# Will this change to a Trainium2 kernel pass its check?

The kernel runs 3 model parts in a row (glmedge, zamba, falcon3) on the 8 cores of one Trainium2 chip. It is written with Tile and Bass and kept as a source tree under src/, which a build step joins into one file. The check builds it, runs it in the instruction-level simulator with the race detector on, and compares the outputs with a reference. The source before the change passes.

## The change

~~~diff
--- a/src/glmedge/plan.py
+++ b/src/glmedge/plan.py
@@ -14,7 +14,7 @@
 PROBS, PROBS_T, MIXED = Place("temp_b", 6400, 1536, 2), Place("temp_b", 9472, 1536, 2), Place("temp_b", 12544, 512, TILES)
 SILU, HID, HID_T = Place("temp_a", 0, 768, 2), Place("temp_a", 1536, 768, 4), Place("temp_a", 4608, 1536, 2)
 RUN = 4
-AT_ONCE = 8
+AT_ONCE = 4
 class Glmedge:
     def __init__(self, k):
         self.k, self.w = k, k.of(NAME)
--- a/src/schedule.py
+++ b/src/schedule.py
@@ -31,6 +31,7 @@
         else:
             k.vectors.turn()
             loom.weave(wo.attention_out(k, g, 0))
+            k.stream.release(4)
         next(attend)
         next(attend)
         if i < 2:
~~~

## Review

The change sets AT_ONCE in src/glmedge/plan.py from 8 to 4 and adds k.stream.release(4) in src/schedule.py. Which lines of src/ name AT_ONCE, release or stream?

~~~text
$ grep -rnE 'AT_ONCE|release|stream' src
src/schedule.py:42:            k.stream.release(4)
src/schedule.py:56:    k.stream.need("gate and up")
src/schedule.py:57:    k.stream.release(6)
src/schedule.py:58:    loom.stream.wait = 0
src/schedule.py:75:            k.stream.need("values")
src/schedule.py:79:        k.stream.need("down")
src/schedule.py:80:        k.stream.rate = 190.0
src/schedule.py:125:            k.stream.need("out")
src/schedule.py:131:        k.stream.need("gate")
src/schedule.py:147:        k.stream.rate = 240.0
src/common/stream.py:11:        self.ring = [k.tc.alloc_semaphore(f"stream_{n}") for n in range(DEPTH)]
src/common/stream.py:26:            self.k.tc.add_manual_dep(section, self.mark, BEHIND, reason="the stream follows PE")
src/common/stream.py:31:    def release(self, count):
src/common/stream.py:50:            self.k.stream.add(label, tile, piece)
src/common/weave.py:19:        self.clock, self.stream = 0, None
src/common/weave.py:28:            self.stream.pass_time(ns)
src/common/pipeline.py:15:        self.k.stream.mark = section.name
src/common/kernel.py:6:from src.common.stream import Stream
src/common/kernel.py:19:        self.stream = Stream(self)
src/common/kernel.py:21:        self.loom.stream = Side(self.stream.flow(), 1e9)
src/zamba/inproj.py:33:        k.stream.mark = nc.tensor.matmul(z.steps[i], k.exchange.operand(i, n), z.wdt[:, n, :], start=n == 0, stop=n == KT - 1).ins.name
src/zamba/inproj.py:36:        k.stream.mark = nc.tensor.matmul(bank[:, :P], z.wbc[:, n, :], k.exchange.operand(i, n), start=n == 0, stop=n == KT - 1).ins.name
src/zamba/inproj.py:45:            k.stream.mark = k.nc.tensor.matmul(to, w, k.exchange.operand(i, n), start=n == 0, stop=n == KT - 1).ins.name
src/zamba/plan.py:3:from src.common.stream import Weight
src/zamba/plan.py:78:        k, w, add = self.k, self.w, self.k.stream.add
src/glmedge/plan.py:3:from src.common.stream import Weight, in_turn
src/glmedge/plan.py:17:AT_ONCE = 8
src/glmedge/plan.py:36:        load = lambda *args: k.stream.load(*args, run=4096)
src/glmedge/plan.py:61:            k.stream.load(tile, piece)
src/glmedge/plan.py:63:            if n < AT_ONCE:
src/glmedge/plan.py:64:                k.stream.load(tile, piece, run=1024)
src/glmedge/plan.py:66:                k.stream.add("gate and up", tile, piece)
src/glmedge/wo.py:8:        k.stream.mark = nc.tensor.matmul(bank[:, :OWN], mixed, g.wo[n], start=n == 0, stop=n == KT - 1).ins.name
src/glmedge/qkv.py:10:            k.stream.mark = nc.tensor.matmul(bank[:, at], x, w[n], start=first, stop=last, skip_group_check=True).ins.name
src/falcon3/chain.py:15:    k.stream.need("falcon3 qkv")
src/falcon3/chain.py:29:    k.stream.need("falcon3 values")
src/falcon3/chain.py:32:    k.stream.need("falcon3 out")
src/falcon3/plan.py:2:from src.common.stream import Weight
src/falcon3/plan.py:54:            k.stream.add("falcon3 values", tile, *((tile[:, b, :], source[:, b, :]) for b in range(4)))
src/falcon3/keys.py:10:    k.stream.load(raw, *((raw[:, b, :], source[:, b, :]) for b in range(2)))
~~~

Src/glmedge/plan.py lines 63 to 66 load the first AT_ONCE gate and up pieces at once and add the rest to the stream; release is called in src/schedule.py lines 42 and 57. How does src/common/stream.py handle release, need, add, and its semaphore ring?

~~~text
$ cat -n src/common/stream.py | sed -n '1,80p'
1	from collections import deque
2	from concourse import mybir
3	from src.common.arena import Place
4	from src.common.types import BF16, P
5	DEPTH, RUN = 8, 512
6	RATE = 400.0
7	BEHIND = mybir.DependencyInfo(mybir.DependencyClass.Sync, mybir.DependencyReason.DATA)
8	class Stream:
9	    def __init__(self, k):
10	        self.k, self.turn, self.queue, self.rate = k, 0, deque(), RATE
11	        self.ring = [k.tc.alloc_semaphore(f"stream_{n}") for n in range(DEPTH)]
12	        self.mark = None
13	    def load(self, tile, *pieces, run=RUN):
14	        sem = self.ring[self.turn % DEPTH]
15	        self.turn += 1
16	        with self.k.tc.tile_critical(name=f"load_{self.turn}", done={(sem, 16 * len(pieces)): [tile]}) as section:
17	            for dst, src in pieces:
18	                self.k.nc.sync.dma_start(dst, src, max_dma_last_dim=run).then_inc(sem, 16)
19	        return section
20	    def add(self, label, tile, *pieces, run=RUN):
21	        self.queue.append((label, tile, pieces, run))
22	    def _next(self):
23	        _, tile, pieces, run = self.queue.popleft()
24	        section = self.load(tile, *pieces, run=run)
25	        if self.mark:
26	            self.k.tc.add_manual_dep(section, self.mark, BEHIND, reason="the stream follows PE")
27	        return sum(dst.nbytes() for dst, _ in pieces)
28	    def flow(self):
29	        while True:
30	            yield self._next() / self.rate if self.queue else 500
31	    def release(self, count):
32	        for _ in range(count):
33	            self._next()
34	    def need(self, label):
35	        while any(one[0] == label for one in self.queue):
36	            self._next()
37	class Weight:
38	    def __init__(self, k, place, name, rows, columns, each, run=1):
39	        self.k, self.each, self.run, self.tiles = k, each, run, []
40	        for first in range(0, rows // P, each):
41	            at = Place(place.region, place.offset + first * columns * 2)
42	            self.tiles.append(k.arena.tile(at, [P, each, columns], BF16, f"{name}_{first}"))
43	    def loads(self, source):
44	        view = source.rearrange("(r p j) c -> p r j c", p=P, j=self.run)
45	        step = self.each // self.run
46	        for i, tile in enumerate(self.tiles):
47	            yield tile, (tile[:].rearrange("p (r j) c -> p r j c", j=self.run), view[:, i * step : i * step + step])
48	    def add(self, label, source):
49	        for tile, piece in self.loads(source):
50	            self.k.stream.add(label, tile, piece)
51	    def __getitem__(self, at):
52	        n, columns = at if isinstance(at, tuple) else (at, slice(None))
53	        return self.tiles[n // self.each][:, n % self.each, columns]
54	    def tiles_of(self, first, last):
55	        return self.tiles[first // self.each : -(-last // self.each)]
56	def in_turn(*each):
57	    for loads in zip(*each):
58	        yield from loads
~~~

The grep showed src/schedule.py with release at lines 42 and 57 and needs at lines 56, 75, 79, 125 and 131. In what order do the calls of src/schedule.py run around the added release?

~~~text
$ cat -n src/schedule.py | sed -n '1,80p'
1	from concourse import mybir
2	from src.common.tables import LOG_EXP
3	from src.common.weave import Side, drain
4	from src.falcon3 import chain as falcon3_chain, keys, rope as falcon3_rope
5	from src.falcon3.plan import Falcon3
6	from src.glmedge import attention, finish as glmedge_finish, mlp, prologue, qkv, wo
7	from src.glmedge.plan import Glmedge
8	from src.zamba import chain, finish as zamba_finish, inproj, out
9	from src.zamba.plan import Zamba
10	ENGINES = {getattr(mybir.EngineType, name) for name in ("PE", "Activation", "DVE", "Pool", "SP")}
11	def loads(k, g, z, f):
12	    k.tables.use(LOG_EXP)
13	    g.load_first()
14	    g.load_rest()
15	    for layer in (g, z, f):
16	        layer.load_vectors()
17	def attention_part(k, g):
18	    loom, due = k.loom, k.exchange.due
19	    g.turn_gain()
20	    prologue.turn_rows(k, g, 0, 0, on_act=False)
21	    prologue.turn_rows(k, g, 0, 1, on_act=True)
22	    prologue.factor(k, g, 0)
23	    loom.weave(qkv.project(k, g, 0))
24	    k.vectors.load()
25	    for i in range(3):
26	        attend = attention.attend(k, g, i)
27	        next(attend)
28	        g.copy_own(i)
29	        if i < 2:
30	            prologue.turn_rows(k, g, i + 1, 0, on_act=True)
31	        else:
32	            k.vectors.turn()
33	            loom.weave(wo.attention_out(k, g, 0))
34	        next(attend)
35	        next(attend)
36	        if i < 2:
37	            prologue.turn_rows(k, g, i + 1, 1, on_act=False)
38	            prologue.factor(k, g, i + 1)
39	            rest = Side(attend, 1500)
40	            loom.weave(qkv.project(k, g, i + 1), rest)
41	            drain(rest)
42	            k.stream.release(4)
43	        else:
44	            drain(Side(wo.second_norm(k, g, 0)), Side(attend))
45	    loom.reach(due["a", 1])
46	    loom.weave(wo.attention_out(k, g, 1))
47	    drain(Side(wo.second_norm(k, g, 1)))
48	    def last_tile():
49	        yield from wo.attention_out(k, g, 2, side=True)
50	        yield from wo.second_norm(k, g, 2)
51	    return Side(last_tile())
52	def mlp_part(k, g, z, f, last):
53	    loom = k.loom
54	    first, second = Side(mlp.factor(k, g, 0)), Side(mlp.factor(k, g, 1))
55	    loom.until(lambda: first.done, first)
56	    k.stream.need("gate and up")
57	    k.stream.release(6)
58	    loom.stream.wait = 0
59	    last.wait = 14500
60	    loom.weave(mlp.gate_up(k, g, 0, (0, 1)), second, last)
61	    z.load_weights()
62	    loom.until(lambda: last.done and second.done, second, last)
63	    z.make_constants()
64	    f.make_constants()
65	    sides, keys_0 = [], Side(keys.turn_keys(k, f, 0), 8000)
66	    for i in range(3):
67	        turned = Side(mlp.turn_hidden(k, g, i), 3000)
68	        if i < 2:
69	            loom.until(lambda: i + 1 in g.factor_m, *sides)
70	            loom.weave(mlp.gate_up(k, g, i + 1, (0,)), turned, keys_0, *sides)
71	        else:
72	            drain(keys_0)
73	            z.start()
74	            loom.until(lambda: 0 in z.row, *sides)
75	            k.stream.need("values")
76	            loom.weave(inproj.project_steps_and_states(k, z, 0), turned, *sides)
77	            loom.weave(inproj.project_values(k, z, 0, (0, 1)), turned, *sides)
78	        loom.until(lambda: turned.done, turned, *sides)
79	        k.stream.need("down")
80	        k.stream.rate = 190.0
~~~

The grep put AT_ONCE at line 17 and its use at line 63 of src/glmedge/plan.py. Where does src/glmedge/plan.py place the gate and up tiles?

~~~text
$ cat -n src/glmedge/plan.py | sed -n '1,80p'
1	from concourse import bass
2	from src.common.arena import Place
3	from src.common.stream import Weight, in_turn
4	from src.common.transposes import turn
5	from src.common.types import BF16, F32, KT, OWN, P, TILES, WIDTH
6	from src.glmedge.config import HIDDEN, NAME
7	WQ, WK, WV = Place("qkv", 0), Place("qkv", 8192), Place("qkv", 12288)
8	WO, GATE, UP, DOWN = Place("wo", 0), Place("gate_up", 0), Place("gate_up", 24576), Place("down", 0)
9	X, X_OWN = Place("down", 0, 4096, TILES), Place("zin", 32768)
10	COS, SIN, GAIN, GAIN_RAW = *(Place("const", at) for at in (3456, 3648, 3840)), Place("temp_a", 0)
11	STATS, FACTORS = Place("temp_b", 14080, 32, 16), Place("const", 4064, 32, TILES)
12	QK, TURNED_QK, BY_COS, BY_SIN = (Place("temp_b", at) for at in (0, 1536, 2304, 3072))
13	V, K_T, Q_T = Place("temp_b", 3840, 256, TILES), Place("temp_b", 4608), Place("temp_b", 5376, 512, 2)
14	PROBS, PROBS_T, MIXED = Place("temp_b", 6400, 1536, 2), Place("temp_b", 9472, 1536, 2), Place("temp_b", 12544, 512, TILES)
15	SILU, HID, HID_T = Place("temp_a", 0, 768, 2), Place("temp_a", 1536, 768, 4), Place("temp_a", 4608, 1536, 2)
16	RUN = 4
17	AT_ONCE = 8
18	class Glmedge:
19	    def __init__(self, k):
20	        self.k, self.w = k, k.of(NAME)
21	        tile = k.arena.tile
22	        self.x = [tile(X, [P, WIDTH], BF16, "x", i) for i in range(TILES)]
23	        self.x_own = tile(X_OWN, [P, TILES, OWN], BF16, "x_own")
24	        self.wq, self.wk, self.wv = (Weight(k, at, name, WIDTH, n, 8, RUN) for at, name, n in ((WQ, "wq", 256), (WK, "wk", P), (WV, "wv", P)))
25	        self.wo = Weight(k, WO, "wo", WIDTH, OWN, 8)
26	        self.gate, self.up = (Weight(k, at, name, WIDTH, HIDDEN, 2, 2) for at, name in ((GATE, "gate"), (UP, "up")))
27	        self.down = Weight(k, DOWN, "down", HIDDEN, WIDTH, 1)
28	        self.cos, self.sin = tile(COS, [P, TILES, 32], BF16, "cos"), tile(SIN, [P, TILES, 32], BF16, "sin")
29	        self.k_t = tile(K_T, [P, TILES * P], BF16, "k_t")
30	        self.v, self.x1, self.factor, self.factor_m, self.qk, self.hid, self.hid_t = {}, {}, {}, {}, {}, {}, {}
31	        self.rounded, self.x2 = {}, {}
32	    def stat(self, n, width=1, place=STATS):
33	        return self.k.arena.tile(place, [P, width], F32, "stat", n)
34	    def load_first(self):
35	        k, w = self.k, self.w
36	        load = lambda *args: k.stream.load(*args, run=4096)
37	        load(self.x[0], (self.x[0][:], w["x"][:P, :]))
38	        self.gain_raw = k.arena.tile(GAIN_RAW, [KT // RUN, RUN * P], BF16, "gain_raw")
39	        load(self.gain_raw, (self.gain_raw[:], w["g_a"].rearrange("(r c) -> r c", c=RUN * P)))
40	        first, second = zip(*(tuple(weight.loads(w[name])) for weight, name in ((self.wq, "w_q"), (self.wk, "w_k"), (self.wv, "w_v"))))
41	        for tile, piece in first + second:
42	            load(tile, piece)
43	        for tile, name in ((self.cos, "cos"), (self.sin, "sin")):
44	            load(tile, (tile[:], w[name].rearrange("(i p) c -> p i c", p=P)))
45	        for i in (1, 2):
46	            load(self.x[i], (self.x[i][:], w["x"][i * P : i * P + P, :]))
47	    def turn_gain(self):
48	        k = self.k
49	        self.gain = k.arena.tile(GAIN, [P, KT], F32, "gain")
50	        bank = k.arena.single("gain_t", BF16)[:].rearrange("p (n f) -> p n f", n=8)
51	        turn(k.nc, k.consts, bank, [self.gain_raw[:, j::RUN] for j in range(RUN)])
52	        turned = bank[:, :RUN, : KT // RUN].rearrange("p j r -> p r j")
53	        k.nc.vector.tensor_copy(self.gain[:].rearrange("p (r j) -> p r j", j=RUN), turned)
54	    def load_vectors(self):
55	        self.k.vectors.pair("g_m", self.w["g_m"])
56	    def copy_own(self, i):
57	        self.k.nc.gpsimd.tensor_copy(self.x_own[:, i, :], self.x[i][:, bass.ds(self.k.early_rank * OWN, OWN)])
58	    def load_rest(self):
59	        k, w = self.k, self.w
60	        for tile, piece in self.wo.loads(w["w_o"]):
61	            k.stream.load(tile, piece)
62	        for n, (tile, piece) in enumerate(in_turn(self.gate.loads(w["w_gate"]), self.up.loads(w["w_up"]))):
63	            if n < AT_ONCE:
64	                k.stream.load(tile, piece, run=1024)
65	            else:
66	                k.stream.add("gate and up", tile, piece)
67	        self.down.add("down", w["w_down"])
~~~

A load takes ring[turn % 8] with a tile_critical, and _next adds a dependency on mark. Hazards to decide: the ring semaphores; a PE mark that blocks SP; bytes of gate_up; order of PE waits. The schedule puts the added release behind wo.attention_out of tile 0, so mark would come from src/glmedge/wo.py line 8. Which matmul does src/glmedge/wo.py mark, and what does it wait for?

~~~text
$ cat -n src/glmedge/wo.py | sed -n '1,60p'
1	from src.common.residual import ROUNDED, X1, send_turned
2	from src.common.types import ALU, BF16, F32, KT, OWN, P
3	def attention_out(k, g, i, side=False):
4	    nc = k.nc
5	    bank = k.arena.wide("wo") if side else k.arena.pair("wo")[0]
6	    for n in range(KT):
7	        mixed = k.exchange.a[i][:, n // 2, n % 2 * P : n % 2 * P + P]
8	        k.stream.mark = nc.tensor.matmul(bank[:, :OWN], mixed, g.wo[n], start=n == 0, stop=n == KT - 1).ins.name
9	        if not side:
10	            yield OWN
11	    rounded = k.arena.tile(ROUNDED, [P, OWN], BF16, "x1_bf16", i)
12	    nc.vector.tensor_tensor(rounded[:], bank[:, :OWN], g.x_own[:, i, :], ALU.add)
13	    g.rounded[i] = rounded
14	    g.x1[i] = k.arena.tile(X1, [P, OWN], F32, "x1", i)
15	    nc.vector.tensor_tensor(g.x1[i][:], bank[:, :OWN], g.x_own[:, i, :], ALU.add)
16	def second_norm(k, g, i):
17	    yield 900
18	    send_turned(k, i, g.rounded[i], k.vectors.own("g_m"))
~~~

The stream side is made in src/common/kernel.py line 21 with 1e9 as second argument, and src/common/weave.py line 28 passes time to it. What does the weave do with that wait?

~~~text
$ cat -n src/common/weave.py | sed -n '1,80p'
1	COLUMNS_PER_NS = 1.5
2	class Side:
3	    def __init__(self, steps, wait=0):
4	        self.steps, self.wait, self.done = steps, wait, False
5	    def pass_time(self, ns):
6	        self.wait -= ns
7	        while not self.done and self.wait <= 0:
8	            wait = next(self.steps, None)
9	            self.done, self.wait = wait is None, wait or 0
10	    def drain(self):
11	        for _ in self.steps:
12	            pass
13	        self.done = True
14	def drain(*sides):
15	    for side in sides:
16	        side.drain()
17	class Loom:
18	    def __init__(self):
19	        self.clock, self.stream = 0, None
20	    def _pass_time(self, ns, sides):
21	        self.clock += ns
22	        for side in sides:
23	            side.pass_time(ns)
24	    def weave(self, main, *sides):
25	        for columns in main:
26	            ns = columns / COLUMNS_PER_NS
27	            self._pass_time(ns, sides)
28	            self.stream.pass_time(ns)
29	    def until(self, ready, *sides):
30	        while not ready():
31	            self._pass_time(250, sides)
32	    def reach(self, time, *sides):
33	        self.until(lambda: self.clock >= time, *sides)
~~~

The weave lets the stream wait 1e9 ns. Both versions number the stream loads alike, since turn grows per load. The grep over src/ listed PE marks in wo.py, qkv.py and inproj.py. Who uses gate_up, wo, qkv or zin as places?

~~~text
$ grep -rnE 'Place\(|\.at\(' src
src/common/arena.py:19:class Place(NamedTuple):
src/common/arena.py:46:        return self.sbuf.tile(list(shape), dtype, name=f"{name}_{i}", offset=place.at(i))
src/common/stream.py:41:            at = Place(place.region, place.offset + first * columns * 2)
src/common/consts.py:4:AT = {name: Place("const", 256 * i) for i, name in enumerate(("ident", "upto", "after", "ones", "hide"))}
src/common/consts.py:5:COLUMNS = Place("const", 256 * len(AT))
src/common/vectors.py:4:RAW, TURNED, ROW, SPREAD = Place("const", 1344), Place("const", 1600), Place("const", 1728), Place("const", 2304)
src/common/vectors.py:5:PAIRS_RAW, PAIRS = Place("const", 4160), Place("const", 4192)
src/common/exchange.py:4:RING_A, RING_B = Place("ring_a", 0, 4128, 3), Place("ring_b", 0, 4128, 3)
src/common/exchange.py:5:SMALL = Place("small_x", 0)
src/common/residual.py:6:X1, ROUNDED, X2, X3 = Place("resid", 0, 1024, TILES), Place("resid", 3072, 512, TILES), Place("resid", 3072), Place("resid", 0)
src/common/residual.py:7:SENT, JUNK = Place("resid", 4608, 544, TILES), Place("resid", 6240)
src/common/residual.py:8:PARTIAL = Place("partial", 0, 4128, 2)
src/zamba/plan.py:6:WZ, WVAL, WBC, WDT, WO = Place("zin", 0), Place("zin", 16384), Place("zin", 32768), Place("zin", 36864), Place("qkv", 0)
src/zamba/plan.py:7:SKIP, FACTORS = Place("const", 3936), Place("const", 4064, 32, TILES)
src/zamba/plan.py:8:U, INTER, TAPS_D, SKIP_D = (Place("temp_b", at) for at in (0, 3872, 14592, 19712))
src/zamba/plan.py:9:VAL_T, GATED = Place("temp_b", 4896), Place("temp_b", 4896)
src/zamba/plan.py:10:PUT, GET = Place("temp_b", 5920, 256, TILES), Place("temp_b", 6688)
src/zamba/plan.py:11:VAL_DT, MIX_T, DECAYED = Place("temp_b", 6944), Place("temp_b", 6944), Place("temp_b", 7968, 1024, 2)
src/zamba/plan.py:12:STEPS, FADE, CROSS = Place("temp_b", 10016), Place("temp_b", 10016), Place("temp_b", 12064)
src/zamba/plan.py:13:FACTOR_ROW, DIAGONAL, DECAYS = Place("temp_b", 12832, 512, 2), Place("temp_b", 13856), Place("temp_b", 14368)
src/zamba/plan.py:14:SILU_Z, SMALL, STATS = Place("temp_b", 20736, 1024, 2), Place("temp_b", 22784, 32, 5), Place("temp_b", 14464, 32, 4)
src/glmedge/plan.py:7:WQ, WK, WV = Place("qkv", 0), Place("qkv", 8192), Place("qkv", 12288)
src/glmedge/plan.py:8:WO, GATE, UP, DOWN = Place("wo", 0), Place("gate_up", 0), Place("gate_up", 24576), Place("down", 0)
src/glmedge/plan.py:9:X, X_OWN = Place("down", 0, 4096, TILES), Place("zin", 32768)
src/glmedge/plan.py:10:COS, SIN, GAIN, GAIN_RAW = *(Place("const", at) for at in (3456, 3648, 3840)), Place("temp_a", 0)
src/glmedge/plan.py:11:STATS, FACTORS = Place("temp_b", 14080, 32, 16), Place("const", 4064, 32, TILES)
src/glmedge/plan.py:12:QK, TURNED_QK, BY_COS, BY_SIN = (Place("temp_b", at) for at in (0, 1536, 2304, 3072))
src/glmedge/plan.py:13:V, K_T, Q_T = Place("temp_b", 3840, 256, TILES), Place("temp_b", 4608), Place("temp_b", 5376, 512, 2)
src/glmedge/plan.py:14:PROBS, PROBS_T, MIXED = Place("temp_b", 6400, 1536, 2), Place("temp_b", 9472, 1536, 2), Place("temp_b", 12544, 512, TILES)
src/glmedge/plan.py:15:SILU, HID, HID_T = Place("temp_a", 0, 768, 2), Place("temp_a", 1536, 768, 4), Place("temp_a", 4608, 1536, 2)
src/falcon3/plan.py:5:WQ, WK, WV, WO = Place("gate_up", 0), Place("gate_up", 16384), Place("gate_up", 24576), Place("gate_up", 32768)
src/falcon3/plan.py:6:VALUES, KEYS_T = Place("down", 0), (Place("wo", 0), Place("down", 16384))
src/falcon3/plan.py:7:SEL, SEL_X, BY_ROW = Place("const", 3968), Place("const", 4000), Place("const", 4224)
src/falcon3/plan.py:8:KEYS = Place("temp_b", 0, 2048, 4), Place("temp_a", 0, 2048, 4)
src/falcon3/plan.py:9:BY_COS, BY_SIN, TURNED, V_NEW, PART = (Place("temp_a", at) for at in (0, 1024, 2048, 2560, 0))
src/falcon3/plan.py:10:Q_SPREAD, SCORES, PROBS = Place("temp_a", 4096), Place("temp_a", 4096), Place("temp_a", 5152)
src/falcon3/plan.py:11:X_T, OUT = Place("temp_a", 6144), Place("temp_a", 6144)
src/falcon3/plan.py:13:    Place("temp_a", at) for at in (7168, 7296, 7360, 7424, 7488, 7616, 7680, 7712, 5696)
src/falcon3/plan.py:15:ROWS_T, SENT = Place("temp_a", 7840), Place("temp_a", 8192)
src/falcon3/plan.py:52:            tile = self.tile(Place(VALUES.region, VALUES.offset + first * 1024), [P, 4, 2 * HEAD], BF16, f"values{first}")
~~~

The schedule calls attention.attend with a next at lines 27, 34 and 35 of src/schedule.py, so the added release falls between two steps of it. What does each step of src/glmedge/attention.py do?

~~~text
$ cat -n src/glmedge/attention.py | sed -n '1,70p'
1	from src.common.softmax import softmax
2	from src.common.transposes import turn
3	from src.common.types import BF16, P
4	from src.glmedge.config import HEADS, SCALE
5	from src.glmedge.plan import MIXED, PROBS, PROBS_T
6	from src.glmedge.rope import rotate, to_dimensions
7	def probabilities(k, g, i, q_t):
8	    nc = k.nc
9	    seen = (i + 1) * P
10	    scores = k.arena.wide("scores")[:].rearrange("p (h s) -> p h s", h=HEADS)
11	    for h in range(HEADS):
12	        nc.tensor.matmul(scores[:, h, :seen], q_t[:, h, :], g.k_t[:, :seen], start=True, stop=False)
13	        nc.tensor.matmul(scores[:, h, i * P : seen], k.consts.ident[:], k.consts.hide[:], start=False, stop=True)
14	    probs = k.arena.tile(PROBS, [P, HEADS, 384], BF16, "probs", i)
15	    softmax(k, probs[:, :, :seen], scores[:, :, :seen], g.stat(4 + i, 4), SCALE)
16	    return probs
17	def attend(k, g, i):
18	    nc = k.nc
19	    turned = rotate(k, g, i)
20	    yield 1500
21	    q_t = to_dimensions(k, g, i, turned)
22	    yield 500
23	    probs = probabilities(k, g, i, q_t)
24	    yield 2200
25	    bank = k.arena.single("probs_t", BF16)[:].rearrange("p (n f) -> p n f", n=8)
26	    turn(nc, k.consts, bank, [probs[:, h, s * P : s * P + P] for s in range(i + 1) for h in range(HEADS)])
27	    probs_t = k.arena.tile(PROBS_T, [P, 6, P], BF16, "probs_t", i)
28	    nc.vector.tensor_copy(probs_t[:, : 2 * i + 2, :], bank[:, : 2 * i + 2, :])
29	    yield 500
30	    mix = k.arena.single("mix")
31	    for s in range(i + 1):
32	        both = probs_t[:, 2 * s : 2 * s + 2, :].rearrange("p h f -> p (h f)")
33	        nc.tensor.matmul(mix[:, : 2 * P], g.v[s][:], both, start=s == 0, stop=s == i)
34	    mixed = k.arena.tile(MIXED, [P, 2 * P], BF16, "mixed", i)
35	    nc.scalar.copy(mixed[:], mix[:, : 2 * P])
36	    k.exchange.gather(("a", i), k.exchange.a[i][:, :, : 2 * P], mixed[:])
~~~

The gate and up tiles are the ones whose load moves; src/schedule.py line 60 weaves mlp.gate_up over them. How does src/glmedge/mlp.py read them, and which tiles does it list as used?

~~~text
$ cat -n src/glmedge/mlp.py | sed -n '1,70p'
1	from src.common.exchange import sums
2	from src.common.norms import rstd_of_parts, rstd_on_act
3	from src.common.residual import partial_sums
4	from src.common.tables import SILU as SILU_SET
5	from src.common.transposes import turn
6	from src.common.types import ACT, ALU, BF16, KT, OWN, P, TILES, WIDTH
7	from src.glmedge.config import EPS, HIDDEN
8	from src.glmedge.plan import FACTORS, HID, HID_T, SILU
9	HALF, BLOCKS = HIDDEN // 2, HIDDEN // P
10	EACH = 4
11	def factor(k, g, i):
12	    yield k.exchange.left(("b", i)) + (0, 0, 6000)[i]
13	    g.factor_m[i] = g.stat(i, place=FACTORS)
14	    rstd_of_parts(k, g.factor_m[i][:], sums(k.exchange.b[i][:]), WIDTH, EPS, rstd_on_act)
15	def gate_up(k, g, i, halves):
16	    nc, pipe, factor = k.nc, k.pipe, g.factor_m[i]
17	    banks = {half: [k.arena.main(2 * half + n, "gate_up") for n in range(2)] for half in halves}
18	    silu = {half: k.arena.tile(SILU, [P, HALF], BF16, "silu", half) for half in halves}
19	    for half in halves:
20	        g.hid[i, half] = k.arena.tile(HID, [P, HALF], BF16, "hid", 2 * i + half)
21	    def evacuate():
22	        for count, half in enumerate(halves, 1):
23	            gate, up = banks[half]
24	            pipe.act(lambda: nc.scalar.activation(silu[half][:], gate[:, :HALF], ACT.Silu, scale=factor[:]))
25	            out = g.hid[i, half][:]
26	            pipe.dve(lambda: nc.vector.scalar_tensor_tensor(out, up[:, :HALF], factor[:], silu[half][:], ALU.mult, ALU.mult), after_act=count)
27	        finished = [factor, *(t for half in halves for t in (*banks[half], silu[half], g.hid[i, half]))]
28	        return {(pipe.by_act, len(halves)): [], (pipe.by_dve, len(halves)): finished}
29	    for first in range(0, KT, EACH):
30	        products = [
31	            (bank[:, :HALF], k.exchange.operand(i, n), w[n, slice(half * HALF, half * HALF + HALF)], n == 0, n == KT - 1)
32	            for n in range(first, first + EACH) for half in halves for bank, w in zip(banks[half], (g.gate, g.up))
33	        ]
34	        used = [k.exchange.b[i], *(t for w in (g.gate, g.up) for t in w.tiles_of(first, first + EACH))]
35	        if first + EACH < KT:
36	            pipe.piece(products, used + [bank for half in halves for bank in banks[half]])
37	        else:
38	            k.tables.use(SILU_SET)
39	            pipe.piece(products, used, evacuate)
40	        yield 2 * HALF * len(halves) * EACH
41	def turn_hidden(k, g, i):
42	    g.hid_t[i] = k.arena.tile(HID_T, [P, BLOCKS, P], BF16, "hid_t", i)
43	    for half in range(2):
44	        bank = k.arena.single("hid_t", BF16)[:].rearrange("p (n f) -> p n f", n=8)
45	        turn(k.nc, k.consts, bank, [g.hid[i, half][:, m * P : m * P + P] for m in range(BLOCKS // 2)])
46	        to = g.hid_t[i][:, half * BLOCKS // 2 : (half + 1) * BLOCKS // 2, :]
47	        (k.nc.scalar.copy if half else k.nc.vector.tensor_copy)(to, bank[:, : BLOCKS // 2, :])
48	        yield 500
49	def down(k, g, i):
50	    pipe, hid_t = k.pipe, g.hid_t[i]
51	    partial = partial_sums(k)
52	    for c in range(4):
53	        bank = k.arena.main(2 + c % 2 if c < 2 or i == TILES - 1 else c % 2, "down")
54	        out = partial[:, 2 * c : 2 * c + 2, :OWN]
55	        products = [(bank[:], hid_t[:, m, :], g.down[m, slice(512 * c, 512 * c + 512)], m == 0, m == BLOCKS - 1) for m in range(BLOCKS)]
56	        evacuate = lambda: pipe.copy_out(c % 2, out, bank[:].rearrange("p (s c) -> p s c", s=2), [bank, partial])
57	        pipe.piece(products, [hid_t, *g.down.tiles], evacuate)
58	        yield 512 * BLOCKS
59	    k.exchange.scatter(("a", i), k.exchange.a[i][:, :, :OWN], partial[:, :, :OWN])
~~~

Which values do HIDDEN, WIDTH, KT, TILES and P have, to count gate and up pieces?

~~~text
$ grep -rnE '^(HIDDEN|WIDTH|KT|TILES|OWN|CORES|P)\b|HIDDEN.*=|KT.*=.*//|^P, |WIDTH, |load_weights|make_constants|Falcon3\(|Zamba\(|Glmedge\(|Weight\(' src
src/schedule.py:61:    z.load_weights()
src/schedule.py:63:    z.make_constants()
src/schedule.py:64:    f.make_constants()
src/schedule.py:142:    g, z, f = Glmedge(k), Zamba(k), Falcon3(k)
src/schedule.py:146:        f.load_weights()
src/common/types.py:6:P = 128
src/common/types.py:8:TILES = 3
src/common/types.py:9:WIDTH = 2048
src/common/types.py:10:CORES = 8
src/common/types.py:11:OWN = WIDTH // CORES
src/common/types.py:12:KT = WIDTH // P
src/zamba/inproj.py:11:    rstd_of_parts(k, factor[:], sums(k.exchange.b[i][:]), WIDTH, EPS)
src/zamba/plan.py:46:    def make_constants(self):
src/zamba/plan.py:77:    def load_weights(self):
src/zamba/plan.py:79:        self.wz, self.wval = (Weight(k, at, name, WIDTH, CHANNELS, 2, 2) for at, name in ((WZ, "wz"), (WVAL, "wval")))
src/zamba/plan.py:84:        self.wo = Weight(k, WO, "zwo", CHANNELS, WIDTH, 1)
src/glmedge/prologue.py:24:    rstd_on_act(k, total[:], total[:], WIDTH, EPS)
src/glmedge/config.py:5:HIDDEN = 768
src/glmedge/mlp.py:14:    rstd_of_parts(k, g.factor_m[i][:], sums(k.exchange.b[i][:]), WIDTH, EPS, rstd_on_act)
src/glmedge/plan.py:24:        self.wq, self.wk, self.wv = (Weight(k, at, name, WIDTH, n, 8, RUN) for at, name, n in ((WQ, "wq", 256), (WK, "wk", P), (WV, "wv", P)))
src/glmedge/plan.py:25:        self.wo = Weight(k, WO, "wo", WIDTH, OWN, 8)
src/glmedge/plan.py:26:        self.gate, self.up = (Weight(k, at, name, WIDTH, HIDDEN, 2, 2) for at, name in ((GATE, "gate"), (UP, "up")))
src/glmedge/plan.py:27:        self.down = Weight(k, DOWN, "down", HIDDEN, WIDTH, 1)
src/falcon3/plan.py:26:    def make_constants(self):
src/falcon3/plan.py:43:    def load_weights(self):
src/falcon3/plan.py:46:            Weight(k, at, f"f{name}", WIDTH, n, 2, 2) for at, name, n in ((WQ, "wq", HEADS * HEAD), (WK, "wk", HEAD), (WV, "wv", HEAD))
src/falcon3/plan.py:56:        self.wo = Weight(k, WO, "fwo", HEADS * HEAD, WIDTH, 1)
src/falcon3/qkv.py:11:    rstd_on_act(k, factor[:], factor[:], WIDTH, EPS)
~~~

KT 16 and two rows per tile give 8 + 8 = 16 gate and up pieces. What do lines 80 to 160 of src/schedule.py take from the queue, and where is falcon3 loaded?

~~~text
$ cat -n src/schedule.py | sed -n '80,159p'
80	        k.stream.rate = 190.0
81	        loom.weave(mlp.down(k, g, i), keys_0, *sides)
82	        sides.append(Side(finished(k, g, z, i)))
83	        if i == 0:
84	            factor = Side(mlp.factor(k, g, 2))
85	            sides.append(factor)
86	        if i < 2:
87	            loom.weave(mlp.gate_up(k, g, i + 1, (1,)), keys_0, *sides)
88	        if i == 0:
89	            z.load_states()
90	    return sides
91	def finished(k, g, z, i):
92	    end = glmedge_finish.finish(k, g, i)
93	    while i not in g.x2:
94	        yield next(end)
95	    after = next(end, 0)
96	    yield k.exchange.left(("b", i)) + (1000, 1500, 3500)[i]
97	    yield from inproj.factors(k, z, i)
98	    if after:
99	        yield 1000
100	        yield from end
101	def zamba_part(k, g, z, f, sides):
102	    loom = k.loom
103	    turned = Side(keys.turn_keys(k, f, 1))
104	    ends, before = [turned], None
105	    def first_output():
106	        end = zamba_finish.finish(k, z, 0, g.x2[0])
107	        while 0 not in z.x3:
108	            yield next(end)
109	        ends.append(Side(end, 8000))
110	        yield 1000
111	        while not turned.done:
112	            yield 500
113	        falcon3_rope.spread_zero(k, f)
114	        yield 500
115	        yield from falcon3_chain.decode(k, f, z.x3[0], lambda: 2 in z.mix_t, lambda: z.sent == 3)
116	    for i in range(3):
117	        rest = sides + ends
118	        if i:
119	            loom.until(lambda: i in z.row, *rest)
120	            loom.weave(inproj.project_steps_and_states(k, z, i), before, *rest)
121	        first = Side(chain.decays_and_links(k, z, i))
122	        if i:
123	            loom.weave(inproj.project_values(k, z, i, (0, 1)), before, first, *rest)
124	            loom.until(lambda: before.done, before, first, *rest)
125	            k.stream.need("out")
126	            loom.weave(out.project_out(k, z, i - 1), first, *rest)
127	            ends.append(Side(first_output() if i == 1 else zamba_finish.finish(k, z, i - 1, g.x2[i - 1])))
128	            rest = sides + ends
129	        loom.weave(inproj.project_values(k, z, i, (2, 3)), first, *rest)
130	        before = Side(chain.values_and_mix(k, z, i))
131	        k.stream.need("gate")
132	        loom.weave(inproj.project_gate(k, z, i), first, before, *rest)
133	        loom.until(lambda: first.done, first, before, *rest)
134	    k.tables.use(LOG_EXP)
135	    k.root.store()
136	    loom.until(lambda: before.done, before, *ends)
137	    loom.weave(out.project_out(k, z, 2), *ends)
138	    k.root.store()
139	    ends.append(Side(zamba_finish.finish(k, z, 2, g.x2[2])))
140	    loom.until(lambda: all(side.done for side in sides + ends), *sides, *ends)
141	def run(k):
142	    g, z, f = Glmedge(k), Zamba(k), Falcon3(k)
143	    with k.tc.manual_schedule(engines=ENGINES):
144	        loads(k, g, z, f)
145	        sides = mlp_part(k, g, z, f, attention_part(k, g))
146	        f.load_weights()
147	        k.stream.rate = 240.0
148	        zamba_part(k, g, z, f, sides)
149	        k.exchange.close()
~~~

## Verdict

1. With KT 16 and two rows per tile, gate and up give 8 + 8 = 16 pieces. Before, 8 loaded at once and two releases of 4 took 8. Now 4 load at once and three releases take 12: 4 + 12 = 16. The "gate and up" queue is empty at src/schedule.py line 56 both times, so release(6) takes the same down pieces.
2. Ring: turn grows per load in an unchanged piece order, so each piece keeps its semaphore.
3. Bytes: the Place grep shows gate_up used by GATE, UP and falcon3 weights; falcon3 loads at schedule line 146, after the gate and up reads. The pieces' bytes do not change.
4. Reads: the matmuls of mlp.gate_up run in sections whose reads Tile orders behind the listed tile of each load; the loads are traced ahead of line 60.
5. Block: the last four loads wait on SP for the final wo matmul of tile 0. That needs g.wo, loaded earlier, and k.exchange.a of tile 0, gathered in attend(0); neither reads a later SP load. Attention reads no gate or up tile. Under manual_schedule (line 143) order likely follows the trace, so no cycle appears.
6. The heaviest risk is step 5, and it comes out safe; late loads likely cost only time.

Forecast: passes.

## The check

~~~text
tile_stack_glmedge_zamba_falcon3.py: 48 modules, 1621 lines
Relative error of output 0 in the simulator: 4.297e-03
Relative error of output 1 in the simulator: 6.489e-03
Relative error of output 2 in the simulator: 7.260e-03
1 passed
~~~

## What the pass rests on

The check passed, with relative errors of 4.297e-03, 6.489e-03 and 7.260e-03. The choice to test is that the last four pieces are issued ahead of mlp.gate_up in the trace. Does Tile at the build report a read of a tile no earlier instruction wrote, or does the simulator?

~~~text
$ grep -rnE 'uninitiali[sz]ed|never written|read before (any )?writ|potentially conflicting|before it is written' lib/concourse
(library or docs, not printed)
~~~

How do lines 28 to 64 read now, with the added release in its place?

~~~text
$ cat -n src/schedule.py | sed -n '25,64p'
25	    for i in range(3):
26	        attend = attention.attend(k, g, i)
27	        next(attend)
28	        g.copy_own(i)
29	        if i < 2:
30	            prologue.turn_rows(k, g, i + 1, 0, on_act=True)
31	        else:
32	            k.vectors.turn()
33	            loom.weave(wo.attention_out(k, g, 0))
34	            k.stream.release(4)
35	        next(attend)
36	        next(attend)
37	        if i < 2:
38	            prologue.turn_rows(k, g, i + 1, 1, on_act=False)
39	            prologue.factor(k, g, i + 1)
40	            rest = Side(attend, 1500)
41	            loom.weave(qkv.project(k, g, i + 1), rest)
42	            drain(rest)
43	            k.stream.release(4)
44	        else:
45	            drain(Side(wo.second_norm(k, g, 0)), Side(attend))
46	    loom.reach(due["a", 1])
47	    loom.weave(wo.attention_out(k, g, 1))
48	    drain(Side(wo.second_norm(k, g, 1)))
49	    def last_tile():
50	        yield from wo.attention_out(k, g, 2, side=True)
51	        yield from wo.second_norm(k, g, 2)
52	    return Side(last_tile())
53	def mlp_part(k, g, z, f, last):
54	    loom = k.loom
55	    first, second = Side(mlp.factor(k, g, 0)), Side(mlp.factor(k, g, 1))
56	    loom.until(lambda: first.done, first)
57	    k.stream.need("gate and up")
58	    k.stream.release(6)
59	    loom.stream.wait = 0
60	    last.wait = 14500
61	    loom.weave(mlp.gate_up(k, g, 0, (0, 1)), second, last)
62	    z.load_weights()
63	    loom.until(lambda: last.done and second.done, second, last)
64	    z.make_constants()
~~~

The lines show the changed order: release at 34, need at 57, release(6) at 58, stream wait at 59, gate_up at 61; the grep points to check_uninitialized_reads in the simulator, and showed no such check in the build. Does gate_up fail when the last four pieces are traced behind it?

The order in the trace guards the last four pieces, gate 6 and 7 and up 6 and 7: line 34 of src/schedule.py issues them ahead of mlp.gate_up at line 61, and need at line 57 stands behind it as a second guard. With the release removed and lines 57 to 59 moved behind the weave, every load is still issued, but the section of the first gate_up for rows 12 to 15 should read unwritten SBUF, and those loads then wait for the readers.

~~~diff
--- a/src/schedule.py
+++ b/src/schedule.py
@@ -31,7 +31,6 @@
         else:
             k.vectors.turn()
             loom.weave(wo.attention_out(k, g, 0))
-            k.stream.release(4)
         next(attend)
         next(attend)
         if i < 2:
@@ -54,11 +53,11 @@
     loom = k.loom
     first, second = Side(mlp.factor(k, g, 0)), Side(mlp.factor(k, g, 1))
     loom.until(lambda: first.done, first)
+    last.wait = 14500
+    loom.weave(mlp.gate_up(k, g, 0, (0, 1)), second, last)
     k.stream.need("gate and up")
     k.stream.release(6)
     loom.stream.wait = 0
-    last.wait = 14500
-    loom.weave(mlp.gate_up(k, g, 0, (0, 1)), second, last)
     z.load_weights()
     loom.until(lambda: last.done and second.done, second, last)
     z.make_constants()
~~~

The build likely accepts the kernel, and the simulator should stop with an uninitialized read of a gate tile of the last four pieces at a PE matmul of the first gate_up: a bad read, not a race.

~~~text
tile_stack_glmedge_zamba_falcon3.py: 48 modules, 1620 lines
E   concourse.bass_interp.WorkerFailure: Worker process crashed during simulation: 1 (exit code 1), 2 (exit code 1), 3 (exit code 1), 4 (exit code 1), 5 (exit code 1), 6 (exit code 1), 7 (exit code 1), 8 (exit code 1)
E   Worker 1 raised RuntimeError: Attempt to read data for sbuf tensor gate_12_0_409 (id: 41) accessed memory that's uninitialized [len(self.mem_ids) = 301]
E   caused by RuntimeError: in instruction I-1099: OpDebugInfo(OpDebugInfoData { op_name: None, tensorizer_id: None, filename: Some("tile_stack_glmedge_zamba_falcon3.py"), lineno: Some(168), bass_funcname: Some("common_pipeline__Pipeline.piece"), kernel_name: Some("test_tile_stack_glmedge_zamba_falcon3:timed_kernel"), 
E   (The other workers' errors are in this exception's `raised`, and on stderr.)
1 failed
~~~

## Why

In src/glmedge/plan.py, AT_ONCE = 4 loads four gate and up pieces at once and queues twelve. Three calls of release(4) in src/schedule.py, two in the i < 2 passes and the added one, trace those twelve ahead of mlp.gate_up; the check passed. In the broken version, without the added release and with need, release(6) and the stream's wait moved behind the first gate_up, worker 1 named an uninitialized read of gate_12, the seventh gate tile, in Pipeline.piece. That run changed release and need together, so it does not show whether need alone would suffice; nor do the runs isolate the ring semaphores or the wait on the wo matmul. In these runs, the kernel held with all sixteen loads traced ahead of the first gate_up, and failed with the last four behind it.

Read before the verdict: src/common/stream.py:1-80, src/schedule.py:1-80, src/glmedge/plan.py:1-80, src/glmedge/wo.py:1-60, src/common/weave.py:1-80, src/glmedge/attention.py:1-70, src/glmedge/mlp.py:1-70, src/schedule.py:80-159.
